# Will this change to a Trainium2 kernel pass its check?

The kernel runs 4 model parts in a row (aimv2, gmlpb, mamba370, rnnt) on the 8 cores of one Trainium2 chip. It is written with Tile and Bass and kept as a source tree under src/, which a build step joins into one file. The check builds it, runs it in the instruction-level simulator with the race detector on, and compares the outputs with a reference. The source before the change passes.

## The change

~~~diff
--- a/src/aimv2/attention.py
+++ b/src/aimv2/attention.py
@@ -1,8 +1,7 @@
 from src.aimv2.attend import Attend
 from src.aimv2.config import TILES
-from src.aimv2.loads import own_rows, qkv_weight
+from src.aimv2.loads import own_rows, qkv_weight, x_tile
 from src.aimv2.norm import Norm
-from src.aimv2.plan import XT
 from src.aimv2.qkv import gains, project, scale_weight, values
 from src.aimv2.scores import Scores
 from src.common import consts, vectors
@@ -12,7 +11,7 @@
 from src.common.lanes import Ring
 from src.common.section import behind, finished, section
 from src.gmlpb.position import permute
-EARLY = ("wp0", "wp1", "wo0", "wo1", "gate0")
+WEIGHTS = (3, 5, 9)
 PIECES = (0, 0, 0, 3, 3, 3, 3, 3, 4, 4)
 def attention(k):
     nc = k.nc
@@ -20,15 +19,14 @@
         norm = Norm(k, k.bank[0:2])
         nc.scalar.preload_act_table_set(LN_EXP)
         ready = consts.first(k)
-        norm.load(0)
-        ga, w = k.io[XT], k.io[XT + 1:]
-        ga.dma(nc.sync.dma_start(out=k["garows"][:], in_=k.ins["aimv2_g_a"].rearrange("(k p) -> k p", p=128)))
-        norm.load(1)
-        norm.load(2)
-        norm.load(3)
-        qkv_weight(k, 0, w[0])
-        norm.load(4)
-        qkv_weight(k, 1, w[1])
+        ga, w, own_lane, vector_lane = k.io[TILES], k.io[TILES + 1:TILES + 4], k.io[TILES + 4], k.io[TILES + 5]
+        for i in range(TILES):
+            x_tile(k, i)
+            if i == 0:
+                ga.dma(nc.sync.dma_start(out=k["garows"][:], in_=k.ins["aimv2_g_a"].rearrange("(k p) -> k p", p=128)))
+            if i in WEIGHTS:
+                qkv_weight(k, WEIGHTS.index(i), w[WEIGHTS.index(i)])
+        k.stream.issue("up4")
         k.pool.hold(nc.tensor, ready)
         k.pool.hold(nc.scalar, ready)
         view = gains(k, ga, k.bank[2])
@@ -36,15 +34,12 @@
         feed, scaled = Feed(), {}
         scores = Scores(k, k.bank[6:8], norm.copied)
         def between(i):
-            if i + XT in range(XT + 1, TILES + 1):
-                k.stream.issue(EARLY[i - 1])
             if i == 0:
                 flip_out(k, k["ga"][:].unsqueeze(1), *view)
             if i == 1:
                 scaled[0] = (k.dve, scale_weight(k, 0, w[0], nc.vector, k.dve))
             if i == 3:
                 scaled[1] = (k.dve, scale_weight(k, 1, w[1], nc.vector, k.dve))
-                qkv_weight(k, 2, w[2])
                 scaled[2] = (k.pool, scale_weight(k, 2, w[2], nc.gpsimd, k.pool))
                 feed.add(project(k, 0, 0, norm, k.bank[2], scaled[0]), project(k, 1, 0, norm, k.bank[3], scaled[1]))
             if i == 6:
@@ -56,10 +51,10 @@
                 scores.step()
         norm.run(between)
         consts.rest(k)
-        own = own_rows(k, k.io[XT + 4])
+        k.dve.hold(nc.gpsimd, norm.freed[TILES - 1])
+        own = own_rows(k, own_lane)
         k.pool.hold(nc.gpsimd, k.pool(nc.gpsimd.memset(k["h0"][:], 0.0)))
-        rows = vectors.load(k, k.io[XT + 5])
-        k.stream.issue("up4")
+        rows = vectors.load(k, vector_lane)
         feed.add(project(k, 0, 2, norm, k.bank[2], scaled[0]), project(k, 1, 2, norm, k.bank[3], scaled[1]))
         for n in (0, 0, 1, 0, 0, 1) + (0,) * 8:
             feed.take()
@@ -77,7 +72,7 @@
         k.pe.hold(nc.gpsimd)
         permute(k)
         k.stream.issue("wzv")
-        attend.weights(0, 0)
+        attend.weights(0, 0, lambda j: scores.step(1, 1))
         for b in range(3):
             attend.weights(b, 1, lambda j: scores.step(j % 2, b + 1))
             if b:
@@ -87,12 +82,12 @@
             attend.products(b, 1, lambda r: scores.step(2, b + 1))
             attend.products(b, 2, lambda r: scores.step(1, b + 1))
             if b < 2:
-                attend.weights(b + 1, 0)
+                attend.weights(b + 1, 0, lambda j: scores.step(1, b + 2))
             attend.normalize(b)
         end = attend.place(2)
         finished(k, "send1a", (k.dve, placed))
         finished(k, "send1b", (k.dve, end))
-        finished(k, list(vectors.PLAN), (k.io[XT + 5], rows))
-        finished(k, ["xo_0", "xo_1", "gm_0", "gm_1"], (k.io[XT + 4], own))
+        finished(k, list(vectors.PLAN), (vector_lane, rows))
+        finished(k, ["xo_0", "xo_1", "gm_0", "gm_1"], (own_lane, own))
         behind(k)
 
--- a/src/aimv2/loads.py
+++ b/src/aimv2/loads.py
@@ -1,5 +1,4 @@
 import concourse.bass as bass
-from src.aimv2.plan import XT
 from src.common.dims import A, AB, ABC, B, C, D
 ALL = slice(None)
 def _cols(name, lo, n, k0=0, k1=1024):
@@ -14,7 +13,7 @@
 FIRST += [("gu5", [128, 2, 8, 256], _two(2560, 256))]
 DOWN = [[(f"down{n}{j}", [128, 8, 512], _down(n, j, cnt)) for j, cnt in enumerate((8, 8, 6))] for n in range(2)]
 def x_tile(k, i):
-    k.io[i % XT].dma(k.nc.sync.dma_start(out=k[f"xt{i % XT}"][:], in_=k.ins["aimv2_x"][128 * i:128 * i + 128, :]))
+    k.io[i].dma(k.nc.sync.dma_start(out=k[f"xt{i}"][:], in_=k.ins["aimv2_x"][128 * i:128 * i + 128, :]))
 def qkv_weight(k, i, lane):
     lane.dma(k.nc.sync.dma_start(out=k["wqkv"][:, :, i, :], in_=k.ins[f"aimv2_w_{'qkv'[i]}"].rearrange("(k p) n -> p k n", p=128)))
 def own_rows(k, lane):
--- a/src/aimv2/norm.py
+++ b/src/aimv2/norm.py
@@ -1,6 +1,5 @@
 from src.aimv2.config import TILES
-from src.aimv2.loads import x_tile
-from src.aimv2.plan import XN, XT
+from src.aimv2.plan import XN
 from src.common.dims import ACT, ALU
 from src.common.flips import flip, flip_out
 from src.common.norms import rstd
@@ -8,16 +7,11 @@
 ROOTS = ((0, 1), (1, 3), (3, 5), (5, 7), (7, 9), (9, 10))
 class Norm:
     def __init__(self, k, banks):
-        self.k, self.ready, self.freed, self.turned, self.banks = k, {}, {}, {}, banks
+        self.k, self.freed, self.turned, self.banks = k, {}, {}, banks
         self.drained, self.root, self.copied, self.squared = {}, {}, {}, 0
-    def load(self, i):
-        if i >= XT:
-            self.k.dve.hold(self.k.nc.sync, self.freed[i - XT])
-        x_tile(self.k, i)
-        self.ready[i] = self.k.io[i % XT].n
     def square(self, i):
-        k, nc, xt, st = self.k, self.k.nc, self.k[f"xt{i % XT}"], self.k["stats1"]
-        k.io[i % XT].hold(nc.scalar, self.ready[i])
+        k, nc, xt, st = self.k, self.k.nc, self.k[f"xt{i}"], self.k["stats1"]
+        k.io[i].hold(nc.scalar)
         k.act.hold(nc.scalar, self.squared)
         self.squared = k.act(nc.scalar.activation(k["junk"][:], xt[:], ACT.Square, scale=1 / 32, accum_out=st[:, 0, i:i + 1]))
         for lo, hi in ROOTS:
@@ -27,10 +21,10 @@
     def scale(self, i):
         k, nc = self.k, self.k.nc
         k.act.hold(nc.vector, self.root[i])
-        k.io[i % XT].hold(nc.vector, self.ready[i])
+        k.io[i].hold(nc.vector)
         if i >= XN:
             k.pe.hold(nc.vector, self.turned[i - XN])
-        self.freed[i] = k.dve(nc.vector.tensor_scalar(k[f"xn{i % XN}"][:], k[f"xt{i % XT}"][:], k["stats1"][:, 1, i:i + 1], None, ALU.mult))
+        self.freed[i] = k.dve(nc.vector.tensor_scalar(k[f"xn{i % XN}"][:], k[f"xt{i}"][:], k["stats1"][:, 1, i:i + 1], None, ALU.mult))
     def turn(self, i):
         k = self.k
         k.dve.hold(k.nc.tensor, self.freed[i])
@@ -55,8 +49,6 @@
                 self.square(i + 3)
             if i + 1 < TILES:
                 self.scale(i + 1)
-            if i + XT - 1 in range(XT, TILES):
-                self.load(i + XT - 1)
             self.turn(i)
             self.drain(i)
             between(i)
--- a/src/aimv2/plan.py
+++ b/src/aimv2/plan.py
@@ -1,8 +1,8 @@
-from src.aimv2.config import DIM, T
+from src.aimv2.config import DIM, T, TILES
 from src.common.arena import CONST, EXTRA, RECV
 from src.common.arena import WORK as W
 from src.common.dims import ABC, BF16, D, F32, OWN
-XT, XN, PT = 5, 4, 8
+XN, PT = 4, 8
 PLAN = {
     "hT": (W, [128, 8, T], BF16),
     "wqkv": (W + 20480, [128, 8, 3, 128], BF16),
@@ -13,8 +13,8 @@
     "ga": (W + 34400 + 256, [128, 8], F32),
     "stats1": (W + 34688, [128, 2, 16], F32),
     "junk": (W + 34816, [128, DIM], BF16),
-    **{f"xn{i}": (W + 38912 + 2048 * i, [128, DIM], BF16) for i in range(XN)},
-    **{f"xt{i}": (W + 47104 + 2048 * i, [128, DIM], BF16) for i in range(XT)},
+    **{f"xn{i}": (W + 36864 + 2048 * i, [128, DIM], BF16) for i in range(XN)},
+    **{f"xt{i}": (W + 45056 + 2048 * i, [128, DIM], BF16) for i in range(TILES)},
     **{f"pT{i}": (W + 38912 + 1024 * i, [128, 512], BF16) for i in range(PT)},
     "diag": (W + 47104, [128, 4, 128], BF16),
     "nmb0": (W + 48128, [128, 512], BF16),
--- a/src/common/kit.py
+++ b/src/common/kit.py
@@ -20,7 +20,7 @@
         self.kept, self.used = {}, None
         self.core = tc.nc.sync.partition_id()
         self.pe, self.act, self.dve, self.pool = self.engine_lanes = [Lane(tc, n) for n in ("pe", "act", "dve", "pool")]
-        self.io = [Lane(tc, f"io{i}") for i in range(11)]
+        self.io = [Lane(tc, f"io{i}") for i in range(16)]
         self.lanes = [*self.engine_lanes, *self.io]
         self.loose = set(self.io)
     def place(self, name, offset, shape, dtype=BF16):
--- a/src/gmlpb/dense_out.py
+++ b/src/gmlpb/dense_out.py
@@ -11,6 +11,9 @@
             tiles = slice(8 * h, 8 * h + 8)
             c = dve(nc.vector.tensor_tensor(prod[:, tiles], side[:, tiles], k["uT"][:, tiles], ALU.mult))
             dve.hold(nc.tensor, c)
+            if h == 0:
+                dve.hold(nc.sync, c)
+                k.stream.issue("rin0")
             k.stream.ready(nc.tensor, f"wout{h}")
             for u in range(8 * h, 8 * h + 8):
                 last = nc.tensor.matmul(k.bank[5][0:ABC, :], prod[:, u, :], k[f"wout{h}"][:, u % 8, :], start=u == 0, stop=False)
--- a/src/gmlpb/spatial.py
+++ b/src/gmlpb/spatial.py
@@ -7,13 +7,17 @@
     with section(k, "gmlpb_spatial"):
         recv, wposT, send, one = k["recv2"], k["wposT"], k["send3"], k["ones"]
         row = slice(64, 65)
-        copied = []
+        copied, started = [], False
         for q in range(2):
             for th in range(2):
                 ps = k.bank[2 * q + th]
                 for c in range(8):
                     nc.tensor.matmul(ps[0:ABC, 0:384], recv[:, c, TILE * q:TILE * q + TILE], wposT[:, c, 384 * th:384 * th + 384], start=c == 0, stop=False)
                 n = pe(nc.tensor.matmul(ps[0:ABC, 0:384], one[row, 0:ABC], k["brow"][row, 384 * th:384 * th + 384], start=False, stop=True))
+                if not started:
+                    started = True
+                    pe.hold(nc.sync, n)
+                    k.stream.issue("down12")
                 engine, lane = (nc.vector, k.dve) if th else (nc.scalar, k.act)
                 pe.hold(engine, n)
                 copy = engine.tensor_copy if th else engine.copy
--- a/src/mamba370/sequence.py
+++ b/src/mamba370/sequence.py
@@ -4,7 +4,7 @@
 from src.mamba370 import link
 from src.mamba370.mix import Mix
 from src.mamba370.project import Project, in_order
-from src.mamba370.steps import running_sum, step_sizes
+from src.mamba370.steps import running_sum, softplus, step_sizes
 EXP = "exp_and_others"
 def sequence(k):
     nc = k.nc
@@ -18,14 +18,15 @@
         k.stream.issue("mwo10")
         nc.scalar.preload_act_table_set(EXP)
         p.tile(2, nc.vector, k.dve)
+        ready = softplus(k, ready)
+        p.tile(3, nc.scalar, k.act)
+        p.tile(0, nc.vector, k.dve)
         mix = Mix(k, k.bank[5:7], running_sum(k, ready, k.bank[7], k.bank[0]))
-        p.tile(3, nc.vector, k.dve)
-        p.tile(0, nc.scalar, k.act)
-        mix.spread(0)
         p.conv(2)
         p.tile(1, nc.scalar, k.act)
+        mix.spread(0)
+        p.conv(3)
         mix.fade(0)
-        p.conv(3)
         mix.spread(1)
         p.conv(0)
         got, copied = link.links(k, [(k.dve, p.u[3]), (k.act, mix.rows), *p.evac.values()], [k.bank[1], k.bank[2], k.bank[0]])
--- a/src/mamba370/steps.py
+++ b/src/mamba370/steps.py
@@ -1,9 +1,10 @@
 from src.common.dims import ACT, ALU
 from src.mamba370.config import DT, T
+def wide(t):
+    return t.unsqueeze(1).to_broadcast([128, 4, 4])
 def step_sizes(k, bank):
     nc, pe, act, dve = k.nc, k.pe, k.act, k.dve
-    xb, ab, da, dt = k["xb"], k["ab"], k["da"], k["dtc"]
-    wide = lambda t: t.unsqueeze(1).to_broadcast([128, 4, 4])
+    xb, ab = k["xb"], k["ab"]
     for r in range(4):
         for kt in range(4):
             last = nc.tensor.matmul(bank[:, 4 * r:4 * r + 4], k["mhT"][:, kt, 128 * r:128 * r + 128], k["wf"][:, kt, DT:DT + 4], start=kt == 0, stop=kt == 3)
@@ -13,7 +14,11 @@
     for func, extra in ((ACT.Abs, {}), (ACT.Exp, {"scale": -1.0}), (ACT.Ln, {"bias": 1.0})):
         act.hold(nc.scalar)
         c = act(nc.scalar.activation(ab[:], (xb if func is ACT.Abs else ab)[:], func, **extra))
-    act.hold(nc.vector, c)
+    return c
+def softplus(k, ready):
+    nc, dve = k.nc, k.dve
+    xb, ab, da, dt = k["xb"], k["ab"], k["da"], k["dtc"]
+    k.act.hold(nc.vector, ready)
     dve(nc.vector.scalar_tensor_tensor(dt[:], xb[:], 0.0, ab[:], ALU.max, ALU.add))
     dve.hold(nc.vector)
     return dve(nc.vector.scalar_tensor_tensor(da[:], dt[:], -1.0, wide(k["hf"][:]), ALU.mult, ALU.mult))
~~~

## Review

The change moves tile addresses, lanes and stream issues. Which files does src hold, so that the placement, lane and stream code can be opened?

~~~text
$ wc -l src/*
    1 src/NAME
   68 src/aimv2/attend.py
   97 src/aimv2/attention.py
   12 src/aimv2/config.py
   64 src/aimv2/dense.py
   32 src/aimv2/down.py
   42 src/aimv2/gate_up.py
   31 src/aimv2/loads.py
   62 src/aimv2/norm.py
   45 src/aimv2/plan.py
   56 src/aimv2/project.py
   38 src/aimv2/qkv.py
   38 src/aimv2/scores.py
  206 src/build.py
   19 src/common/arena.py
   43 src/common/consts.py
   10 src/common/dims.py
    8 src/common/exchange.py
   23 src/common/feed.py
   15 src/common/flips.py
   36 src/common/kit.py
   31 src/common/lanes.py
   17 src/common/norms.py
   28 src/common/outputs.py
   27 src/common/section.py
   44 src/common/stream.py
   44 src/common/vectors.py
    2 src/gmlpb/config.py
   76 src/gmlpb/dense_in.py
   27 src/gmlpb/dense_out.py
   34 src/gmlpb/loads.py
   23 src/gmlpb/plan.py
   30 src/gmlpb/position.py
   25 src/gmlpb/spatial.py
   26 src/main.py
    3 src/mamba370/config.py
   33 src/mamba370/link.py
   12 src/mamba370/loads.py
   59 src/mamba370/mix.py
   45 src/mamba370/own.py
   38 src/mamba370/plan.py
   49 src/mamba370/project.py
   63 src/mamba370/sequence.py
   34 src/mamba370/steps.py
   23 src/mamba370/weights.py
    2 src/rnnt/config.py
   23 src/rnnt/drive.py
   36 src/rnnt/last.py
   24 src/rnnt/loads.py
   62 src/rnnt/loop.py
   97 src/rnnt/mlp.py
   23 src/rnnt/plan.py
   49 src/schedule.py
 2055 total
~~~

The listing shows src/aimv2/plan.py, src/schedule.py and src/common/stream.py, likely deciding the placement and order. Which byte ranges do the tiles of src/aimv2/plan.py cover, and what lies near the new xt and xn addresses?

~~~text
$ cat -n src/aimv2/plan.py | sed -n '1,45p'
1	from src.aimv2.config import DIM, T
2	from src.common.arena import CONST, EXTRA, RECV
3	from src.common.arena import WORK as W
4	from src.common.dims import ABC, BF16, D, F32, OWN
5	XT, XN, PT = 5, 4, 8
6	PLAN = {
7	    "hT": (W, [128, 8, T], BF16),
8	    "wqkv": (W + 20480, [128, 8, 3, 128], BF16),
9	    "qT": (W + 26624, [128, T], BF16),
10	    "kT": (W + 29184, [128, T], BF16),
11	    "v": (W + 31744, [128, 10, 132], BF16),
12	    "garows": (W + 34400, [8, 128], BF16),
13	    "ga": (W + 34400 + 256, [128, 8], F32),
14	    "stats1": (W + 34688, [128, 2, 16], F32),
15	    "junk": (W + 34816, [128, DIM], BF16),
16	    **{f"xn{i}": (W + 38912 + 2048 * i, [128, DIM], BF16) for i in range(XN)},
17	    **{f"xt{i}": (W + 47104 + 2048 * i, [128, DIM], BF16) for i in range(XT)},
18	    **{f"pT{i}": (W + 38912 + 1024 * i, [128, 512], BF16) for i in range(PT)},
19	    "diag": (W + 47104, [128, 4, 128], BF16),
20	    "nmb0": (W + 48128, [128, 512], BF16),
21	    "nmb1": (W + 49152, [128, 512], BF16),
22	    "mixn": (W + 50176, [128, 4, 128], BF16),
23	    "send1a": (W + 57344, [128, 8, ABC], BF16),
24	    "send1b": (EXTRA + 6144, [128, 8, D], BF16),
25	    "mx": (CONST + 5216, [128, 10, 4], F32),
26	    "nm": (CONST + 5376, [128, 10], F32),
27	    "rinv": (CONST + 5440, [128, 12], F32),
28	    "recv1a": (RECV, [128, 8, ABC], BF16),
29	    "recv1b": (RECV + 1536, [128, 8, D], BF16),
30	    "x1_0": (W, [ABC, DIM], F32),
31	    "x1_1": (W + 4096, [128, 512], F32),
32	    "h2_0": (W + 6144, [ABC, DIM], BF16),
33	    "h2_1": (W + 8192, [128, 512], BF16),
34	    "h2T": (W + 9216, [128, 8, OWN], BF16),
35	    "y0_0": (W + 12352, [ABC, DIM], BF16),
36	    "y0_1": (W + 14400, [128, 512], BF16),
37	    "stats2": (W + 15424, [128, 16], F32),
38	    "hid": (W + 32768, [128, 22, OWN], BF16),
39	    "sg0": (W + 39808, [128, 3, OWN], BF16),
40	    "sg1": (W + 40768, [128, 3, OWN], BF16),
41	    "xo_0": (W + 59136, [ABC, DIM], BF16),
42	    "xo_1": (W + 61184, [128, 512], BF16),
43	    "gm_0": (W + 62208, [ABC, DIM], BF16),
44	    "gm_1": (W + 64256, [128, 512], BF16),
45	}
~~~

The listing named src/schedule.py. In what order does it list the stream loads, and in which slots?

~~~text
$ cat -n src/schedule.py | sed -n '1,49p'
1	from src.aimv2 import loads as aimv2_loads
2	from src.aimv2.attention import attention
3	from src.aimv2.dense import dense
4	from src.common import exchange, outputs, vectors
5	from src.common.dims import AB, ABC
6	from src.common.section import section
7	from src.gmlpb import loads as gmlpb_loads
8	from src.gmlpb.dense_out import dense_out
9	from src.gmlpb.spatial import spatial
10	from src.mamba370 import loads as mamba_loads
11	from src.mamba370.sequence import sequence
12	from src.rnnt.last import last
13	from src.rnnt import loads as rnnt_loads
14	LOADS = [*gmlpb_loads.POSITION, *aimv2_loads.FIRST, *mamba_loads.W_IN, *aimv2_loads.DOWN[0], *gmlpb_loads.W_IN, *gmlpb_loads.W_OUT,
15	         *aimv2_loads.DOWN[1], *mamba_loads.W_OUT[0], *rnnt_loads.GATES, *mamba_loads.W_OUT[1], *rnnt_loads.DENSE]
16	SLOT = [*range(14), 0,
17	        1, 2, 3,
18	        4, 5, 6,
19	        7, 8, 9, 10, 11,
20	        12, 13, 0,
21	        1, 2,
22	        7, 8, 9, 10,
23	        11, 3,
24	        7, 8, 1, 2, 11]
25	def run(k):
26	    outs = k.outs
27	    attention(k)
28	    turn = "R e S t -> S e R t"
29	    exchange.send(k, (k["recv1a"][:], k["send1a"][:], turn), (k["recv1b"][:], k["send1b"][:], turn))
30	    with section(k, "vectors"):
31	        vectors.turn(k, k.bank[4:6])
32	    dense(k)
33	    exchange.send(k, (k["recv2"][:], k["gvn"][:].rearrange("p (s f) -> p s f", s=8), "R t S f -> S t R f"))
34	    spatial(k)
35	    exchange.send(k, (k["recv3"][:], k["send3"][:], "R f S q t -> S f R q t"))
36	    dense_out(k)
37	    exchange.send(k, (k["recv4"][:], k["send4"][:], "R p q l -> S p R q l"))
38	    y1, = outputs.gather(k, ("y1_all", k["y1"][:]))
39	    sequence(k)
40	    exchange.send(k, (k["recv5"][:], k["send5"][:], "R p S f l -> S p R f l"))
41	    first, = outputs.gather(k, ("y0_first", k["y0_0"][:]))
42	    last(k)
43	    outputs.store(k, outs[1], y1, ABC)
44	    y2, = outputs.gather(k, ("y2_all", k["y2"][:]))
45	    rest, = outputs.gather(k, ("y0_rest", k["y0_1"][:]))
46	    outputs.store(k, outs[0], first, ABC)
47	    outputs.store(k, outs[2], y2, AB)
48	    outputs.store_last(k, outs[0], rest)
49	    outputs.store_halves(k, outs[3], outputs.gather_halves(k, k["y3"]))
~~~

The listing named src/common/stream.py, which has 44 lines. How does issue choose a lane, which waits does it place on the sync queue, and how many items does one call send?

~~~text
$ cat -n src/common/stream.py | sed -n '1,44p'
1	from src.common.arena import RING, SLOT, SLOTS
2	from src.common.lanes import Lane
3	from src.common.section import finished
4	class Stream:
5	    def __init__(self, k, loads, slots):
6	        self.k, self.loads, self.next = k, loads, 0
7	        self.lane = [Lane(k.tc, f"slot{s}") for s in range(SLOTS)]
8	        self.slot = {load[0]: s for load, s in zip(loads, slots, strict=True)}
9	        self.holder, self.freed = {}, set()
10	        self.credit, self.arrival = {}, {}
11	        k.lanes += self.lane
12	        k.loose |= set(self.lane)
13	    def restart(self):
14	        self.credit, self.arrival = {}, {}
15	    def take(self, engine):
16	        name, shape, _ = self.loads[self.next]
17	        s = self.slot[name]
18	        old = self.holder.get(s)
19	        assert old is None or old in self.freed, f"{name} would overwrite {old}, which is still in use"
20	        for lane, count in self.credit.pop(s, ()):
21	            lane.hold(engine, count)
22	        self.holder[s] = name
23	        self.next += 1
24	        return self.k.place(name, RING + SLOT * s, shape)
25	    def issue(self, upto):
26	        k = self.k
27	        while upto not in self.holder.values() or self.holder[self.slot[upto]] != upto:
28	            name, _, parts = self.loads[self.next]
29	            t, lane = self.take(k.nc.sync), self.lane[self.slot[name]]
30	            for where, src in parts(k):
31	                lane.dma(k.nc.sync.dma_start(out=t[where], in_=src))
32	            self.arrival[name] = lane.n
33	            finished(k, name, (lane, lane.n))
34	    def ready(self, engine, *names):
35	        for name in names:
36	            if name in self.arrival:
37	                self.lane[self.slot[name]].hold(engine, self.arrival[name])
38	    def release(self, name, lane, count, last=True):
39	        s = self.slot[name]
40	        arrived = [(self.lane[s], self.arrival[name])] if name in self.arrival else []
41	        finished(self.k, name, *arrived, (lane, count))
42	        if last:
43	            self.credit[s] = ((lane, count),)
44	            self.freed.add(name)
~~~

src/common/stream.py lines 15 to 33 show issue walking the list up to the name and asserting a freed slot; src/schedule.py lines 14 to 24 give list order and slots. Where do WORK, EXTRA, RECV, CONST and RING begin in src/common/arena.py?

~~~text
$ cat -n src/common/arena.py | sed -n '1,19p'
1	from concourse import mybir
2	from src.common.dims import BF16, F32
3	KB = 1024
4	TOTAL = 206 * KB
5	CONST = 0
6	RECV = 6 * KB
7	WORK = 22 * KB
8	RING = 86 * KB
9	SLOT = 8 * KB
10	SLOTS = 14
11	EXTRA = RING + SLOT * SLOTS
12	class Arena:
13	    def __init__(self, nc):
14	        self.nc = nc
15	        self.slab = nc.alloc_sbuf_tensor("arena", [128, TOTAL], mybir.dt.uint8)
16	        self.base = 16512
17	        self.bank = [nc.alloc_psum_tensor(f"bank{b}", [128, 512], F32) for b in range(8)]
18	    def place(self, name, offset, shape, dtype=BF16):
19	        return self.nc.alloc_sbuf_tensor_at(name, list(shape), dtype, offset=self.base + offset)
~~~

src/common/arena.py lines 7 to 11 give WORK 64 KB, and xt9 ends at WORK + 45056 + 20480 = WORK + 65536, the ring's start. The new xt6 to xt9 cover xo, gm and send1a bytes; xt0 to xt2 cover pT, diag, nmb and mixn bytes. Who issues the xo and gm loads in src/aimv2/loads.py?

~~~text
$ cat -n src/aimv2/loads.py | sed -n '1,31p'
1	import concourse.bass as bass
2	from src.aimv2.plan import XT
3	from src.common.dims import A, AB, ABC, B, C, D
4	ALL = slice(None)
5	def _cols(name, lo, n, k0=0, k1=1024):
6	    return lambda k: [(ALL, k.ins[name][k0:k1, lo:lo + n].rearrange("(k p) n -> p k n", p=128))]
7	def _two(lo, n):
8	    return lambda k: [((ALL, i), k.ins[f"aimv2_w_{m}"][:, lo:lo + n].rearrange("(k p) n -> p k n", p=128)) for i, m in enumerate(("gate", "up"))]
9	def _down(n, j, cnt):
10	    return lambda k: [((ALL, slice(0, cnt)), k.ins["aimv2_w_down"][1024 * j:1024 * j + 128 * cnt, 512 * n:512 * n + 512].rearrange("(k p) n -> p k n", p=128))]
11	FIRST = [(f"wo{j}", [128, 4, 1024], _cols("aimv2_w_o", 0, 1024, 512 * j, 512 * j + 512)) for j in range(2)]
12	for _j in range(5):
13	    FIRST += [(f"{m}{_j}", [128, 8, 512], _cols(f"aimv2_w_{m}", 512 * _j, 512)) for m in ("gate", "up")]
14	FIRST += [("gu5", [128, 2, 8, 256], _two(2560, 256))]
15	DOWN = [[(f"down{n}{j}", [128, 8, 512], _down(n, j, cnt)) for j, cnt in enumerate((8, 8, 6))] for n in range(2)]
16	def x_tile(k, i):
17	    k.io[i % XT].dma(k.nc.sync.dma_start(out=k[f"xt{i % XT}"][:], in_=k.ins["aimv2_x"][128 * i:128 * i + 128, :]))
18	def qkv_weight(k, i, lane):
19	    lane.dma(k.nc.sync.dma_start(out=k["wqkv"][:, :, i, :], in_=k.ins[f"aimv2_w_{'qkv'[i]}"].rearrange("(k p) n -> p k n", p=128)))
20	def own_rows(k, lane):
21	    nc, x, g = k.nc, k.ins["aimv2_x"], k.ins["aimv2_g_m"]
22	    pid = nc.gpsimd.partition_id()
23	    abc, d = k["xo_0"], k["xo_1"]
24	    lane.dma(nc.gpsimd.dma_start(out=abc[0:A, :], in_=x[0:480, :].rearrange("(i r) f -> i r f", i=10)[:, bass.ds(pid * 6, 6), :]))
25	    for out, lo, hi, n in ((abc[A:AB, :], 480, 512, B), (abc[AB:ABC, :], 512, 768, C)):
26	        lane.dma(nc.gpsimd.dma_start(out=out, in_=x[lo:hi, :][bass.ds(pid * n, n), :]))
27	    for n in range(2):
28	        lane.dma(nc.gpsimd.dma_start(out=d[D * n:D * n + D, :], in_=x[768:1280, 512 * n:512 * n + 512][bass.ds(pid * D, D), :]))
29	        lane.dma(nc.gpsimd.dma_start(out=k["gm_1"][D * n:D * n + D, :], in_=g[512 * n:512 * n + 512].partition_broadcast(D)))
30	    lane.dma(nc.gpsimd.dma_start(out=k["gm_0"][:], in_=g.partition_broadcast(ABC)))
31	    return lane.n
~~~

src/aimv2/loads.py lines 20 to 31 issue xo and gm loads on the gpsimd queue, after the hold added to attention.py. For the stream, what do section, finished and behind do with lanes and tiles across a section's end?

~~~text
$ cat -n src/common/section.py | sed -n '1,27p'
1	from contextlib import contextmanager
2	@contextmanager
3	def section(k, name):
4	    for lane in k.lanes:
5	        lane.restart()
6	    k.stream.restart()
7	    k.used, k.early, done = {}, {}, {}
8	    with k.tc.tile_critical(name=name, done=done):
9	        yield
10	        ends = [(lane, lane.n) for lane in k.lanes if lane.n and lane not in k.loose]
11	        for tensor_name, tensor in k.used.items():
12	            for lane, count in k.early.get(tensor_name, ends):
13	                done.setdefault((lane.sem, count), []).append(tensor[:])
14	        for lane in k.lanes:
15	            if lane.n:
16	                done.setdefault((lane.sem, lane.n), [])
17	    k.used = None
18	def finished(k, names, *at):
19	    for n in [names] if isinstance(names, str) else names:
20	        k.early[n] = at
21	def behind(k):
22	    t = k["scrap"]
23	    k.dve(k.nc.vector.memset(t[0:1, 0:1], 0.0))
24	    k.act(k.nc.scalar.copy(t[32:33, 0:1], k["eps"][32:33, :]))
25	    if k.pool.n:
26	        k.pool.hold(k.nc.gpsimd)
27	        k.pool(k.nc.gpsimd.memset(t[64:65, 0:1], 0.0))
~~~

src/common/section.py lines 10 to 16 hand Tile the end counts per tensor, with early ends from finished. Which lines in src issue, await or release each stream name, in particular down12 and rin0?

~~~text
$ grep -rnE 'stream\.|\.release\(|\.issue\(' src
src/aimv2/down.py:6:        k.stream.ready(nc.tensor, f"down{n}{f // 8}")
src/aimv2/down.py:11:                k.stream.release(f"down{n}{j}", pe, c, last=False)
src/aimv2/down.py:22:            k.stream.ready(nc.tensor, f"down{n}{f // 8}")
src/aimv2/down.py:28:                    k.stream.release(f"down{n}{j}", pe, c)
src/aimv2/project.py:11:            k.stream.ready(nc.tensor, f"wo{h // 4}")
src/aimv2/project.py:21:        k.stream.release(f"wo{j}", pe, c)
src/aimv2/dense.py:18:        k.stream.issue("wpg")
src/aimv2/dense.py:19:        k.stream.take(nc.vector)
src/aimv2/dense.py:28:                k.stream.issue(ISSUE[g])
src/aimv2/attention.py:40:                k.stream.issue(EARLY[i - 1])
src/aimv2/attention.py:62:        k.stream.issue("up4")
src/aimv2/attention.py:79:        k.stream.issue("wzv")
src/aimv2/gate_up.py:20:                k.stream.ready(nc.tensor, name)
src/aimv2/gate_up.py:29:                        k.stream.release(name, pe, c)
src/common/section.py:6:    k.stream.restart()
src/gmlpb/dense_in.py:28:        k.stream.ready(nc.tensor, name)
src/gmlpb/dense_in.py:62:                k.stream.ready(nc.tensor, name)
src/gmlpb/dense_in.py:69:        k.stream.release(f"win{j}", pe, pe.n)
src/gmlpb/dense_out.py:14:            k.stream.ready(nc.tensor, f"wout{h}")
src/gmlpb/dense_out.py:20:            k.stream.release(f"wout{h}", pe, c)
src/gmlpb/position.py:6:        k.stream.ready(g, name)
src/gmlpb/position.py:12:            k.stream.release(name, k.pool, c)
src/mamba370/sequence.py:18:        k.stream.issue("mwo10")
src/mamba370/sequence.py:47:        k.stream.release("wf", k.pe, k.pe.n)
src/mamba370/sequence.py:62:        k.stream.issue("mwo11")
src/mamba370/own.py:34:            k.stream.ready(nc.tensor, f"mwo{n}{q // 8}")
src/mamba370/own.py:39:                k.stream.release(f"mwo{n}{h}", pe, c)
src/mamba370/weights.py:10:    k.stream.ready(nc.vector, name)
src/mamba370/weights.py:18:    k.stream.release(name, dve, dve(last), last=part > 0)
src/rnnt/drive.py:11:        k.stream.ready(nc.tensor, "rin0", "rin1")
src/rnnt/drive.py:22:        k.stream.release(f"rin{h}", pe, c)
src/rnnt/last.py:27:        k.stream.issue("rup0")
src/rnnt/last.py:28:        k.stream.issue("rdn0")
src/rnnt/last.py:32:        k.stream.issue("rdn1")
src/rnnt/loop.py:29:    k.stream.ready(nc.tensor, "rback0", "rback1")
src/rnnt/loop.py:61:        k.stream.release(f"rback{h}", pe, pe.n)
src/rnnt/mlp.py:8:    k.stream.ready(k.nc.tensor, "rwo")
src/rnnt/mlp.py:56:    k.stream.ready(nc.tensor, "rup0", "rup1", "rdn0", "rdn1")
src/rnnt/mlp.py:90:        k.stream.release(name, pe, c)
~~~

Lists of loads in aimv2, gmlpb, mamba370 and rnnt give the names and order in LOADS. Which load names do those lists hold, so that slots can be assigned to down12 and rin0?

~~~text
$ grep -rnE 'POSITION =|W_IN =|W_OUT =|GATES =|DENSE =|\(f?"(w|m|r|down|gate|up|gu)|\+= \[' src
src/aimv2/down.py:11:                k.stream.release(f"down{n}{j}", pe, c, last=False)
src/aimv2/down.py:28:                    k.stream.release(f"down{n}{j}", pe, c)
src/aimv2/project.py:21:        k.stream.release(f"wo{j}", pe, c)
src/aimv2/dense.py:18:        k.stream.issue("wpg")
src/aimv2/attention.py:15:EARLY = ("wp0", "wp1", "wo0", "wo1", "gate0")
src/aimv2/attention.py:62:        k.stream.issue("up4")
src/aimv2/attention.py:79:        k.stream.issue("wzv")
src/aimv2/loads.py:8:    return lambda k: [((ALL, i), k.ins[f"aimv2_w_{m}"][:, lo:lo + n].rearrange("(k p) n -> p k n", p=128)) for i, m in enumerate(("gate", "up"))]
src/aimv2/loads.py:11:FIRST = [(f"wo{j}", [128, 4, 1024], _cols("aimv2_w_o", 0, 1024, 512 * j, 512 * j + 512)) for j in range(2)]
src/aimv2/loads.py:13:    FIRST += [(f"{m}{_j}", [128, 8, 512], _cols(f"aimv2_w_{m}", 512 * _j, 512)) for m in ("gate", "up")]
src/aimv2/loads.py:14:FIRST += [("gu5", [128, 2, 8, 256], _two(2560, 256))]
src/aimv2/loads.py:15:DOWN = [[(f"down{n}{j}", [128, 8, 512], _down(n, j, cnt)) for j, cnt in enumerate((8, 8, 6))] for n in range(2)]
src/gmlpb/dense_in.py:10:        out.append((f"win{f // 1024}", f % 1024, step))
src/gmlpb/dense_in.py:69:        k.stream.release(f"win{j}", pe, pe.n)
src/gmlpb/dense_out.py:20:            k.stream.release(f"wout{h}", pe, c)
src/gmlpb/loads.py:17:POSITION = [(f"wp{h}", [ABC, 4, T], _w_pos(h)) for h in range(2)]
src/gmlpb/loads.py:18:W_IN = [(f"win{j}", [128, 4, 1024], _w_in(j)) for j in (1, 2, 0)]
src/gmlpb/loads.py:19:W_OUT = [(f"wout{h}", [ABC, 8, DIM], _w_out(h)) for h in range(2)]
src/mamba370/sequence.py:18:        k.stream.issue("mwo10")
src/mamba370/sequence.py:47:        k.stream.release("wf", k.pe, k.pe.n)
src/mamba370/sequence.py:62:        k.stream.issue("mwo11")
src/mamba370/own.py:39:                k.stream.release(f"mwo{n}{h}", pe, c)
src/mamba370/weights.py:9:    name, src, n = ("wpg", k["wpg"], 260) if part == 2 else ("wzv", k["wzv"][:, part], 256)
src/mamba370/loads.py:11:W_IN = [("wzv", [128, 2, 8, 256], _zv), ("wpg", [128, 8, 260], _pg), ("wf", [128, 4, 772], None)]
src/mamba370/loads.py:12:W_OUT = [[(f"mwo{n}{h}", [128, 8, 512], _out(n, h)) for h in range(2)] for n in range(2)]
src/rnnt/drive.py:22:        k.stream.release(f"rin{h}", pe, c)
src/rnnt/last.py:27:        k.stream.issue("rup0")
src/rnnt/last.py:28:        k.stream.issue("rdn0")
src/rnnt/last.py:32:        k.stream.issue("rdn1")
src/rnnt/loop.py:61:        k.stream.release(f"rback{h}", pe, pe.n)
src/rnnt/mlp.py:89:    for name in ("rwo", "rup0", "rup1", "rdn0", "rdn1"):
src/rnnt/plan.py:12:    **{n: (W + 49440 + 512 * i, [128, 128], F32) for i, n in enumerate(("rg", "zg", "ng", "rn", "rn2", "zh", "omz", "nt"))},
src/rnnt/loads.py:13:GATES = [(f"rin{h}", [128, 2, 3, 512], _gates("rnnt_w_in", h, [(0, 0, 3)])) for h in range(2)]
src/rnnt/loads.py:14:GATES += [(f"rback{h}", [128, 2, 3, 512], _gates("rnnt_w_back", h, [(0, 2, 1), (1, 0, 2)])) for h in range(2)]
src/rnnt/loads.py:15:DENSE = [("rwo", [128, 4, 512], _plain("rnnt_w_o", 0, 512, 0, 512))]
src/rnnt/loads.py:16:DENSE += [(f"rup{h}", [128, 4, 1024], _plain("rnnt_w_mup", 1024 * h, 1024, 0, 512)) for h in range(2)]
src/rnnt/loads.py:17:DENSE += [(f"rdn{h}", [128, 8, 512], _plain("rnnt_w_mdown", 0, 512, 1024 * h, 1024 * h + 1024)) for h in range(2)]
src/build.py:33:            todo += [x for x in ast.walk(n) if isinstance(x, ast.NamedExpr)]
src/build.py:117:            outer += [x for x in (*(y.annotation for y in args), getattr(n, "returns", None)) if x]
~~~

By src/schedule.py lines 14 to 24 and the load lists, down12 takes slot 0 after gu5, mwo00 and mwo01 take slots 1 and 2 after wzv and wpg, and rin0 takes slot 7. For attention, new steps run inside weights. What does src/aimv2/scores.py write, into which banks and tiles, and when?

~~~text
$ cat -n src/aimv2/scores.py | sed -n '1,38p'
1	from src.aimv2.config import BLOCKS
2	from src.common.dims import ALU, AX
3	from src.common.lanes import Ring
4	class Scores:
5	    def __init__(self, k, banks, copied):
6	        self.k, self.ring, self.copied, self.row_count, self.used = k, Ring(banks), copied, {}, {}
7	        self.todo = [(b, t, j) for b, (c0, n) in enumerate(BLOCKS) for j in range(3) for t in range(c0 // 128, (c0 + n) // 128)]
8	    def step(self, count=1, block=None):
9	        k, nc = self.k, self.k.nc
10	        for _ in range(count):
11	            if not self.todo or block is not None and self.todo[0][0] > block:
12	                return
13	            b, t, j = self.todo.pop(0)
14	            c0, n = BLOCKS[j]
15	            k.act.hold(nc.tensor, max(self.copied[0, b], self.copied[1, j]))
16	            bank = self.ring.take(nc.tensor)
17	            k.pe.hold(nc.vector, k.pe(nc.tensor.matmul(bank[:, 0:n], k["qT"][:, 128 * t:128 * t + 128], k["kT"][:, c0:c0 + n], start=True, stop=True)))
18	            self.ring.give((k.dve, k.dve(nc.vector.tensor_reduce(k["mx"][:, t, j:j + 1], bank[:, 0:n], AX.X, ALU.max))))
19	            if not self.todo or self.todo[0][0] > b:
20	                self.close(b)
21	    def close(self, b):
22	        k, nc, (c0, n) = self.k, self.k.nc, BLOCKS[b]
23	        t0, cnt = c0 // 128, n // 128
24	        k.dve.hold(nc.vector)
25	        k.dve(nc.vector.tensor_reduce(k["nm"][:, t0:t0 + cnt], k["mx"][:, t0:t0 + cnt, 0:3], AX.X, ALU.max, negate=True))
26	        k.dve.hold(nc.vector)
27	        if b:
28	            k.pe.hold(nc.vector, self.used["diag"])
29	        for t in range(cnt):
30	            last = nc.vector.tensor_scalar(k["diag"][:, t, :], k["ident"][:], k["nm"][:, t0 + t:t0 + t + 1], None, ALU.mult)
31	        k.dve.hold(nc.tensor, k.dve(last))
32	        bank = self.ring.take(nc.tensor)
33	        self.used["diag"] = k.pe(nc.tensor.matmul(bank[:, 0:n], k["ones"][:], k["diag"][:, 0:cnt, :], start=True, stop=True))
34	        k.pe.hold(nc.scalar, self.used["diag"])
35	        if b > 1:
36	            k.pe.hold(nc.scalar, self.used[b - 2])
37	        self.row_count[b] = k.act(nc.scalar.copy(k[f"nmb{b % 2}"][:, 0:n], bank[:, 0:n]))
38	        self.ring.give((k.act, self.row_count[b]))
~~~

src/aimv2/scores.py lines 29 to 37 write diag on the vector queue and nmb on the scalar queue, and line 36 needs used[b - 2], set elsewhere. Does src/aimv2/attend.py call the step given to weights in both halves, and where does it set used and take banks?

~~~text
$ cat -n src/aimv2/attend.py | sed -n '1,68p'
1	from src.aimv2.config import BLOCKS, CLASSES, GROUPS, SCALE
2	from src.aimv2.plan import PT
3	from src.common.dims import A, ACT, ALU, BF16, CORES, STEPS
4	class Attend:
5	    def __init__(self, k, scores, banks, acc):
6	        self.k, self.scores, self.banks, self.acc = k, scores, banks, acc
7	        self.freed, self.read, self.exp, self.slot, self.turn = {}, {}, {}, {}, 0
8	        self.acc_free = self.mix_free = 0
9	    def weights(self, b, g, between=lambda j: None):
10	        k, nc, (r0, cnt), (c0, n) = self.k, self.k.nc, GROUPS[g], BLOCKS[b]
11	        for j in range(cnt):
12	            k.act.hold(nc.tensor, self.freed.get(j, 0))
13	            nc.tensor.matmul(self.banks[j][:, 0:n], k["kT"][:, 128 * (r0 + j):128 * (r0 + j) + 128], k["qT"][:, c0:c0 + n], start=True, stop=False)
14	            between(j)
15	        k.act.hold(nc.tensor, self.scores.row_count[b])
16	        for j in range(cnt):
17	            row = slice(32 * j, 32 * j + 1)
18	            last = nc.tensor.matmul(self.banks[j][:, 0:n], k["ones"][row, :], k[f"nmb{b % 2}"][row, 0:n], start=False, stop=True)
19	        self.scores.used[b] = c = k.pe(last)
20	        for j in range(cnt):
21	            s = self.turn % PT
22	            k.pe.hold(nc.scalar, max(c, self.read.get(s, 0)))
23	            self.freed[j] = self.exp[b, r0 + j] = k.act(nc.scalar.activation(k[f"pT{s}"][:, 0:n], self.banks[j][:, 0:n], ACT.Exp, scale=SCALE))
24	            self.slot[b, r0 + j] = s
25	            self.turn += 1
26	    def products(self, b, g, between):
27	        k, nc, (r0, cnt), nt = self.k, self.k.nc, GROUPS[g], BLOCKS[b][1] // 128
28	        if g == 0:
29	            k.act.hold(nc.tensor, self.acc_free)
30	        for r in range(r0, r0 + cnt):
31	            k.act.hold(nc.tensor, self.exp[b, r])
32	            s = self.slot[b, r]
33	            for t in range(nt):
34	                out = self.acc[t // 2][:, 256 * (t % 2):256 * (t % 2) + 129]
35	                last = nc.tensor.matmul(out, k[f"pT{s}"][:, 128 * t:128 * t + 128], k["v"][:, r, 0:129], start=r == 0 and t % 2 == 0, stop=r == 9 and t % 2 == 1, skip_group_check=True)
36	            self.read[s] = self.last_product = k.pe(last)
37	            between(r)
38	    def normalize(self, b):
39	        k, nc, nt = self.k, self.k.nc, BLOCKS[b][1] // 128
40	        k.pe.hold(nc.vector, self.last_product)
41	        for h in range(nt // 2):
42	            k.dve(nc.vector.reciprocal(k["rinv"][:, 4 * b + 2 * h:4 * b + 2 * h + 2], self.acc[h][:].rearrange("p (t f) -> p t f", t=2)[:, :, 128]))
43	        k.dve.hold(nc.scalar)
44	        k.pe.hold(nc.scalar, self.mix_free)
45	        for t in range(nt):
46	            out = self.acc[t // 2][:, 256 * (t % 2):256 * (t % 2) + 128]
47	            last = nc.scalar.activation(k["mixn"][:, t, :], out, ACT.Copy, scale=k["rinv"][:, 4 * b + t:4 * b + t + 1])
48	        self.acc_free = k.act(last)
49	    def place(self, b):
50	        k, nc, nt = self.k, self.k.nc, BLOCKS[b][1] // 128
51	        k.act.hold(nc.tensor, self.acc_free)
52	        bank = self.scores.ring.take(nc.tensor)
53	        ps = bank[:].bitcast(BF16)
54	        for t in range(nt):
55	            last = nc.tensor.transpose(ps[:, 128 * t:128 * t + 128], k["mixn"][:, t, :], k["ident"][:])
56	        self.mix_free = k.pe(last)
57	        k.pe.hold(nc.vector, self.mix_free)
58	        for blk, lo, cols, name, core, cores, off, w in CLASSES:
59	            if blk == b:
60	                out, cells = k[name][:, core:core + cores, off:off + w], ps[:, lo:lo + cols]
61	                if w == A:
62	                    out, cells = out.rearrange("p c (i j) -> p c i j", i=STEPS), cells.rearrange("p (i c j) -> p c i j", i=STEPS, c=CORES)
63	                else:
64	                    cells = cells.rearrange("p (c l) -> p c l", l=w)
65	                last = nc.vector.tensor_copy(out, cells)
66	        c = k.dve(last)
67	        self.scores.ring.give((k.dve, c))
68	        return c
~~~

src/aimv2/attend.py lines 15 to 22 and scores.py lines 27 to 37 hold each nmb and pT write on earlier counts; used[0] is set before close(2) can come. The norm loop orders squares, scales and turns, and the change removes its loads and ready counts. Which engine reads xt and in what order, and does scale wait on its square?

~~~text
$ cat -n src/aimv2/norm.py | sed -n '8,62p'
8	ROOTS = ((0, 1), (1, 3), (3, 5), (5, 7), (7, 9), (9, 10))
9	class Norm:
10	    def __init__(self, k, banks):
11	        self.k, self.ready, self.freed, self.turned, self.banks = k, {}, {}, {}, banks
12	        self.drained, self.root, self.copied, self.squared = {}, {}, {}, 0
13	    def load(self, i):
14	        if i >= XT:
15	            self.k.dve.hold(self.k.nc.sync, self.freed[i - XT])
16	        x_tile(self.k, i)
17	        self.ready[i] = self.k.io[i % XT].n
18	    def square(self, i):
19	        k, nc, xt, st = self.k, self.k.nc, self.k[f"xt{i % XT}"], self.k["stats1"]
20	        k.io[i % XT].hold(nc.scalar, self.ready[i])
21	        k.act.hold(nc.scalar, self.squared)
22	        self.squared = k.act(nc.scalar.activation(k["junk"][:], xt[:], ACT.Square, scale=1 / 32, accum_out=st[:, 0, i:i + 1]))
23	        for lo, hi in ROOTS:
24	            if i == hi - 1:
25	                c = rstd(k, st[:, 1, lo:hi], st[:, 0, lo:hi], [(k.act, self.squared)])
26	                self.root.update({t: c for t in range(lo, hi)})
27	    def scale(self, i):
28	        k, nc = self.k, self.k.nc
29	        k.act.hold(nc.vector, self.root[i])
30	        k.io[i % XT].hold(nc.vector, self.ready[i])
31	        if i >= XN:
32	            k.pe.hold(nc.vector, self.turned[i - XN])
33	        self.freed[i] = k.dve(nc.vector.tensor_scalar(k[f"xn{i % XN}"][:], k[f"xt{i % XT}"][:], k["stats1"][:, 1, i:i + 1], None, ALU.mult))
34	    def turn(self, i):
35	        k = self.k
36	        k.dve.hold(k.nc.tensor, self.freed[i])
37	        self.wait(k.nc.tensor, i - 2)
38	        self.view, self.turned[i] = flip(k, self.banks[i % 2], k[f"xn{i % XN}"], 128, 8)
39	    def drain(self, i):
40	        k, out = self.k, self.k["hT"][:, :, 128 * i:128 * i + 128]
41	        if i in ON_ACT:
42	            k.pe.hold(k.nc.scalar, self.turned[i])
43	            self.drained[i] = (k.act, k.act(k.nc.scalar.copy(out, self.view)))
44	        else:
45	            self.drained[i] = (k.dve, flip_out(k, out, self.view, self.turned[i]))
46	    def wait(self, engine, tile):
47	        for lane in (self.k.dve, self.k.act):
48	            lane.hold(engine, max((c for t, (at, c) in self.drained.items() if at is lane and t <= tile), default=0))
49	    def run(self, between):
50	        for i in range(3):
51	            self.square(i)
52	        self.scale(0)
53	        for i in range(TILES):
54	            if i + 3 < TILES:
55	                self.square(i + 3)
56	            if i + 1 < TILES:
57	                self.scale(i + 1)
58	            if i + XT - 1 in range(XT, TILES):
59	                self.load(i + XT - 1)
60	            self.turn(i)
61	            self.drain(i)
62	            between(i)
~~~

norm.py line 29 holds scale on its root. Remaining open are, among others, weights.py, link.py, qkv.py and exchange.py. Does the changed kernel pass the check?

## Verdict

1. Memory. xt becomes ten tiles, W + 45056 to W + 65536, ending at the ring's start; xn starts where junk ends, W + 36864. xt6 to xt9 cover xo and gm. Before, they were disjoint; now gpsimd holds on freed[9]. norm.py lines 29 to 33 put each square before its scale, so all xt readers are covered.
2. pT over xn1 to xn3 and xt0: attend.py line 22 holds PE counts after the turns, which waited on freed. diag and nmb over xt1 and xt2: for nmb, scores.py line 34 holds likewise. send1a over xt6 is written in place, after the norm.
3. Loads no longer reuse an xt; each has its own lane, and io[10] to io[15] are separate.
4. Extra score steps: close(2) needs used[0], set by attend.py line 19 before block 1's weights; line 15 still holds row_count. Holds name earlier counts, so no cycle follows.
5. Stream: down12 (slots 12, 13, 0) and rin0 (slots 1, 2, 7) follow holders last used in the dense section. Arrival across sections rests on done, as finished registers it; heaviest risk, likely sound. weights.py was not opened beyond the lines that the greps print, and its wzv and wpg releases stay open.
6. Sequence: softplus keeps the act hold; da still precedes running_sum. link.py was not read. Likely result: it passes.

Forecast: passes.

## The check

~~~text
tile_stack_aimv2_gmlpb_mamba370_rnnt.py: 51 modules, 1900 lines
Relative error of output 0 in the simulator: 3.386e-03
Relative error of output 1 in the simulator: 5.303e-03
Relative error of output 2 in the simulator: 7.127e-03
Relative error of output 3 in the simulator: 8.396e-03
1 passed
~~~

## What the pass rests on

The run passed, without showing why. The wait of gpsimd on freed[9] ahead of own_rows looks like the base for sharing xt6 to xt9 with xo and gm. Which waits does src/aimv2/qkv.py set for gpsimd in scale_weight, and could they order the same accesses?

~~~text
$ cat -n src/aimv2/qkv.py | sed -n '1,38p'
1	from src.aimv2.config import CHUNKS, VTILES
2	from src.common.dims import ALU
3	from src.common.flips import flip
4	def gains(k, lane, bank):
5	    k.nc.gpsimd.memset(k["v"][:, :, 128:129], 1.0)
6	    lane.hold(k.nc.tensor)
7	    return flip(k, bank, k["garows"], 8, 1)
8	def scale_weight(k, i, lane, engine, mine):
9	    lane.hold(engine)
10	    k.dve.hold(engine)
11	    for kt in range(8):
12	        last = engine.tensor_scalar(k["wqkv"][:, kt, i], k["wqkv"][:, kt, i], k["ga"][:, kt:kt + 1], None, ALU.mult)
13	    return mine(last)
14	def project(k, i, chunk, norm, bank, scaled):
15	    nc, (c0, n, tile) = k.nc, CHUNKS[chunk]
16	    for kt in range(8):
17	        if kt == 0:
18	            scaled[0].hold(nc.tensor, scaled[1])
19	            norm.wait(nc.tensor, tile)
20	            k.act.hold(nc.tensor, norm.copied.get((i, chunk - 1), 0))
21	        last = nc.tensor.matmul(bank[:, 0:n], k["wqkv"][:, kt, i, :], k["hT"][:, kt, c0:c0 + n], start=kt == 0, stop=kt == 7)
22	        if kt == 7:
23	            k.pe.hold(nc.scalar, k.pe(last))
24	            norm.copied[i, chunk] = k.act(nc.scalar.copy(k["qk"[i] + "T"][:, c0:c0 + n], bank[:, 0:n]))
25	        if kt % 2:
26	            yield
27	def values(k, g, norm, bank, scaled):
28	    nc, (r0, cnt) = k.nc, VTILES[g]
29	    scaled[0].hold(nc.tensor, scaled[1])
30	    norm.wait(nc.tensor, r0 + cnt - 1)
31	    for r in range(cnt):
32	        for kt in range(8):
33	            cols = slice(128 * (r0 + r), 128 * (r0 + r) + 128)
34	            last = nc.tensor.matmul(bank[:, 128 * r:128 * r + 128], k["hT"][:, kt, cols], k["wqkv"][:, kt, 2, :], start=kt == 0, stop=kt == 7)
35	        if r == cnt - 1:
36	            k.pe.hold(nc.scalar, k.pe(last))
37	            norm.copied["v"] = k.act(nc.scalar.copy(k["v"][:, r0:r0 + cnt, 0:128], bank[:, 0:128 * cnt].rearrange("p (r e) -> p r e", e=128)))
38	        yield
~~~

Another hold on the gpsimd queue ahead of own_rows that reaches scale(9) would make the one on freed[9] redundant. Which lines in src/aimv2 hold nc.gpsimd or use it as an engine, and do any stand before own_rows?

~~~text
$ grep -rnE gpsimd src/aimv2
src/aimv2/attention.py:43:                scaled[2] = (k.pool, scale_weight(k, 2, w[2], nc.gpsimd, k.pool))
src/aimv2/attention.py:54:        k.dve.hold(nc.gpsimd, norm.freed[TILES - 1])
src/aimv2/attention.py:56:        k.pool.hold(nc.gpsimd, k.pool(nc.gpsimd.memset(k["h0"][:], 0.0)))
src/aimv2/attention.py:72:        k.pe.hold(nc.gpsimd)
src/aimv2/loads.py:21:    pid = nc.gpsimd.partition_id()
src/aimv2/loads.py:23:    lane.dma(nc.gpsimd.dma_start(out=abc[0:A, :], in_=x[0:480, :].rearrange("(i r) f -> i r f", i=10)[:, bass.ds(pid * 6, 6), :]))
src/aimv2/loads.py:25:        lane.dma(nc.gpsimd.dma_start(out=out, in_=x[lo:hi, :][bass.ds(pid * n, n), :]))
src/aimv2/loads.py:27:        lane.dma(nc.gpsimd.dma_start(out=d[D * n:D * n + D, :], in_=x[768:1280, 512 * n:512 * n + 512][bass.ds(pid * D, D), :]))
src/aimv2/loads.py:28:        lane.dma(nc.gpsimd.dma_start(out=k["gm_1"][D * n:D * n + D, :], in_=g[512 * n:512 * n + 512].partition_broadcast(D)))
src/aimv2/loads.py:29:    lane.dma(nc.gpsimd.dma_start(out=k["gm_0"][:], in_=g.partition_broadcast(ABC)))
src/aimv2/qkv.py:5:    k.nc.gpsimd.memset(k["v"][:, :, 128:129], 1.0)
~~~

Within src/aimv2 the grep shows no hold of gpsimd on scale(9) but line 54 of src/aimv2/attention.py; at i == 3 the k.dve.hold of gpsimd in scale_weight reaches the end of the vector engine's scale_weight(k, 1, ...), emitted after scale(4) and before scale(5). Without line 54, does anything else order own_rows after the reads of xt6 to xt9?

The change places xt6 to xt9 over xo_0, xo_1, gm_0 and gm_1, so own_rows on the gpsimd queue overwrites bytes that square and scale read. The hold of gpsimd on freed[9] orders these writes after scale(9) and, through each root, after the squares. Without it, gpsimd has waited on the vector lane only up to the end of the vector engine's scale_weight(k, 1, ...), which comes before scale(5), so nothing orders the xo and gm writes with the reads of xt6 to xt9.

~~~diff
--- a/src/aimv2/attention.py
+++ b/src/aimv2/attention.py
@@ -51,7 +51,6 @@
                 scores.step()
         norm.run(between)
         consts.rest(k)
-        k.dve.hold(nc.gpsimd, norm.freed[TILES - 1])
         own = own_rows(k, own_lane)
         k.pool.hold(nc.gpsimd, k.pool(nc.gpsimd.memset(k["h0"][:], 0.0)))
         rows = vectors.load(k, vector_lane)
~~~

The run should stop in the race detector with RaceCondition, naming a gpsimd DMA write of xo_0 or another xo or gm tile against a vector or scalar read of xt6 to xt9.

~~~text
tile_stack_aimv2_gmlpb_mamba370_rnnt.py: 51 modules, 1899 lines
E   concourse.bass_interp.WorkerRaceCondition: Worker process crashed during simulation: 1 (exit code 1), 2 (exit code 1), 3 (exit code 1), 4 (exit code 1), 5 (exit code 1), 6 (exit code 1), 7 (exit code 1), 8 (exit code 1)
E   Worker 1 raised bass_rust.RaceCondition: Single-core race (core 0)
E   WRITE(timed_kernel/xo_0_573) without proper synchronization with prior op READ(timed_kernel/xt6_127) which is DVE instruction #28, but this WRITE is only synchronized with DVE instructions through #26. The current op is SDMA packets on SWDGE queue 0 (qPoolDynamic) engines 0,1,2,3,4,5,6,7,8,9 (#0 on engine 0).
E   Prior Instruction I-357 : DVE TensorScalarPtr wait:S[io6]>=16 out=[dt.bfloat16@timed_kernel/xn2_237_set:[[1024, 128], [1, 1024]]] in=[dt.bfloat16@timed_kernel/xt6_127_set:[[1024, 128], [1, 1024]], dt.float32@timed_kernel/stats1_188_set+22:[[32, 128], [1, 1]]] op0=AluOpType.mult reverse0=False op1=AluOpType.bypass reverse1=False apply_transpose=False is_tensor_scalar_addr=False is_scalar_tensor_tensor=False is_tensor_tensor_scan=False negate_second_output=False  update:S[dve]++1 layer=timed_kernel
E   Current Instruction I-575 :  PL DMACopy out=[dt.bfloat16@timed_kernel/xo_0_573_set:[[1024, 60], [1, 1], [1, 1024]], R64[Pool_bcreg0_lo:Pool_bcreg0_hi]] in=[dt.bfloat16@aimv2_x_set:R[Pool_tmp_4461][[49152, 10], [1024, 6], [1, 1024]], R64[Pool_bcreg0_lo:Pool_bcreg0_hi]] queue=qPoolDynamic mode=Copy oob_is_err=True cce_op=AluOpType.bypass single_packet=False ant_dge_precooked=False  update:S[io14]+=16 layer=timed_kernel
E   Prior READ AP: PhysicalAccessPattern(ap=[[1024, 128], [1, 1024]], offset=0, dtype=dt.bfloat16, dynamic_ap_info=None, memref='timed_kernel/xt6_127', memsetref='timed_kernel/xt6_127_set', shape_register=None, bass_ap=None)
E   Current WRITE AP: PhysicalAccessPattern(ap=[[1024, 60], [1, 1], [1, 1024]], offset=0, dtype=dt.bfloat16, dynamic_ap_info=None, memref='timed_kernel/xo_0_573', memsetref='timed_kernel/xo_0_573_set', shape_register=None, bass_ap=None)
E   Shadow view of prior READ:27
E   Shadow view of current WRITE:216
E   Prior Instruction Traceback:
E     File "test_sim_stack_aimv2_gmlpb_mamba370_rnnt.py", line 1161, in test_tile_stack_aimv2_gmlpb_mamba370_rnnt
E       _rtest()
E     File "test_sim_stack_aimv2_gmlpb_mamba370_rnnt.py", line 867, in test_tile_stack_aimv2_gmlpb_mamba370_rnnt
E       _ret = tile_stack_aimv2_gmlpb_mamba370_rnnt_kernel(tc, ins, outs)
E     File "src/main.py:26, in tile_stack_aimv2_gmlpb_mamba370_rnnt_kernel
E       schedule__run(k)
E     File "src/schedule.py:27, in schedule__run
E       aimv2_attention__attention(k)
E     File "src/aimv2/attention.py:52, in aimv2_attention__attention
E       norm.run(between)
E     File "src/aimv2/norm.py:51, in run
E       self.scale(i + 1)
E     File "src/aimv2/norm.py:27, in scale
E       self.freed[i] = k.dve(nc.vector.tensor_scalar(k[f"xn{i % aimv2_plan__XN}"][:], k[f"xt{i}"][:], k["stats1"][:, 1, i:i + 1], None, common_dims__ALU.mult))
E   Current Instruction Traceback:
E     File "test_sim_stack_aimv2_gmlpb_mamba370_rnnt.py", line 1161, in test_tile_stack_aimv2_gmlpb_mamba370_rnnt
E       _rtest()
E     File "test_sim_stack_aimv2_gmlpb_mamba370_rnnt.py", line 867, in test_tile_stack_aimv2_gmlpb_mamba370_rnnt
E       _ret = tile_stack_aimv2_gmlpb_mamba370_rnnt_kernel(tc, ins, outs)
E     File "src/main.py:26, in tile_stack_aimv2_gmlpb_mamba370_rnnt_kernel
E       schedule__run(k)
E     File "src/schedule.py:27, in schedule__run
E       aimv2_attention__attention(k)
E     File "src/aimv2/attention.py:54, in aimv2_attention__attention
E       own = aimv2_loads__own_rows(k, own_lane)
E     File "src/aimv2/loads.py:23, in aimv2_loads__own_rows
E       lane.dma(nc.gpsimd.dma_start(out=abc[0:common_dims__A, :], in_=x[0:480, :].rearrange("(i r) f -> i r f", i=10)[:, aimv2_loads__bass.ds(pid * 6, 6), :]))
E   caused by RuntimeError: in instruction I-575: OpDebugInfo(OpDebugInfoData { op_name: None, tensorizer_id: None, filename: Some("tile_stack_aimv2_gmlpb_mamba370_rnnt.py"), lineno: Some(529), bass_funcname: Some("aimv2_loads__own_rows"), kernel_name: Some("test_tile_stack_aimv2_gmlpb_mamba370_rnnt:timed_kernel"), 
E   (The other workers' errors are in this exception's `raised`, and on stderr.)
1 failed
~~~

## Why

In the changed src/aimv2/plan.py, xt6 ends at W + 59392, while xo_0 begins at W + 59136, so the two share bytes. In src/aimv2/attention.py, gpsimd holds on the dve semaphore for freed[9], the count of scale(9), before own_rows starts its DMAs. With the hold the check passed; with that line alone removed, worker 1 raised RaceCondition: the write of xo_0 on qPoolDynamic was synchronized with DVE only through #26, while the read of xt6 was #28. These runs do not isolate the other overlaps, the prefetches of down12 and rin0, or the reordered Mamba sequence. Across these versions, xo_0 writes passed where they touched no xt bytes or waited for scale(9), and failed where they shared bytes with xt6 without that wait.

Read before the verdict: src/aimv2/plan.py:1-45, src/schedule.py:1-49, src/common/stream.py:1-44, src/common/arena.py:1-19, src/aimv2/loads.py:1-31, src/common/section.py:1-27, src/aimv2/scores.py:1-38, src/aimv2/attend.py:1-68, src/aimv2/norm.py:8-62.
